# Will this change to a Trainium2 kernel pass its check?

The kernel runs 3 model parts in a row (f5, fnetb, gmlpl) on the 8 cores of one Trainium2 chip. It is written with Tile and Bass and kept as a source tree under src/, which a build step joins into one file. The check builds it, runs it in the instruction-level simulator with the race detector on, and compares the outputs with a reference. The source before the change passes.

## The change

~~~diff
--- a/src/f5/attention.py
+++ b/src/f5/attention.py
@@ -1,5 +1,6 @@
 from concourse import mybir
-from src.f5.config import E, KT, SCALE, T
+from src.common.warm import warm
+from src.f5.config import E, KT, SCALE, T, WARM_TOP
 ALU, ACTF, AX = mybir.AluOpType, mybir.ActivationFunctionType, mybir.AxisListType
 HALF = T // 2
 UNITS = 4
@@ -72,6 +73,7 @@
     ahead = iter([(n, i) for n in range(UNITS) for i in range(3)] + [None] * AHEAD)
     for _ in range(AHEAD):
         at.maximum(*next(ahead))
+        warm(nc, arena, consts, 4, WARM_TOP)
     q, v = late(nc, arena, s, b)
     for n in range(UNITS):
         at.row(n)
--- a/src/f5/config.py
+++ b/src/f5/config.py
@@ -5,5 +5,6 @@
 EPS = 1e-6
 SCALE = 0.125
 PER_CORE = D // CORES
-WARM_MOD, WARM_ROPE, WARM_MIX, WARM_NORM, WARM_END = 60, 12, 14, 16, 0
+WARM_MOD, WARM_ROPE, WARM_MIX, WARM_NORM, WARM_END = 60, 16, 30, 16, 12
+WARM_TOP = 3
 
--- a/src/fnetb/config.py
+++ b/src/fnetb/config.py
@@ -3,5 +3,5 @@
 KD, KF, SLOTS = D // 128, HALF_FF // 128, T // MINE
 EPS = 1e-6
 HALF_D = D // 2
-WARM_NORM, WARM_END = 14, (66, 66)
+WARM_NORM, WARM_END = 15, (74, 74)
 
--- a/src/fnetb/plan.py
+++ b/src/fnetb/plan.py
@@ -11,7 +11,7 @@
         self.up = [Cols(arena, region, f"fn_up{i}", [128, KD, HALF_FF], 2) for i, region in enumerate((first, second))]
         self.down = [Rows(arena, region, f"fn_down{i}", [128, KF, D], 2) for i, region in enumerate((first, second))]
         lay(Region(zones["f5"][0], 4096), ct_rows=([128, 2, SLOTS * 128], BF16), ct_turn=([128, 2, SLOTS, 128], BF16))
-        lay(Region(*zones["proj"]), rows=([1, 5 * D], BF16), ga=([128, D], BF16), gb=([128, D], BF16), bb=([128, D], BF16))
+        lay(Region(*zones["proj"]), rows=([128, 5 * D], BF16), ga=([128, D], BF16), gb=([128, D], BF16), bb=([128, D], BF16))
         lay(Region(*zones["act"]), x0=([128, SLOTS, D], BF16), uT=([128, KD, 2 * MINE], BF16), z=([128, D], F32), zn=([128, D], BF16),
             xT=([128, KD, MINE], BF16), hT=([128, KF, MINE], BF16), part0=([128, HALF_D], BF16), part1=([128, HALF_D], BF16),
             recv0=([128, HALF_D], BF16), recv1=([128, HALF_D], BF16), res=([128, D], F32))
--- a/src/fnetb/tables.py
+++ b/src/fnetb/tables.py
@@ -1,14 +1,15 @@
-def turn(nc, arena, s, f, consts, bank):
+def permute(nc, s, f):
     rows = f.ct_rows[:, :, :].rearrange("t w (a c u p) -> t w a u c p", a=2, c=8, u=2)
     for j in range(4):
         dst = f.ct_turn[:, :, j, :].rearrange("t w (c p) -> t w c p", c=8)
-        last = s.up("pool", nc.gpsimd.tensor_copy(dst, rows[:, :, 1 - j // 2, j % 2, :, :]))
-    s.wait(nc.tensor, last)
+        s.up("pool", nc.gpsimd.tensor_copy(dst, rows[:, :, 1 - j // 2, j % 2, :, :]))
+    s.keep(f.ct_rows[:, :, :], f.ct_turn[:, :, :, :], by="pool")
+def turn(nc, arena, s, f, consts, bank):
     for part in range(2):
         out = arena.bank16(bank + part, 512)
         for j in range(4):
             ins = nc.tensor.transpose(out[:, j * 128 : (j + 1) * 128], f.ct_turn[:, part, j, :], consts.eye)
         s.wait(nc.scalar, s.up("pe", ins))
         s.up("act", nc.scalar.mul(f.ct[:, :, part, :], out.rearrange("p (j t) -> p j t", j=4), (1.0, -1.0)[part]))
-    s.keep(f.ct_rows[:, :, :], f.ct_turn[:, :, :, :], f.ct[:, :, :, :], consts.all[:, :], *arena.banks(bank, bank + 1), by="pe act pool")
+    s.keep(f.ct_turn[:, :, :, :], f.ct[:, :, :, :], consts.all[:, :], *arena.banks(bank, bank + 1), by="pe act")
 
--- a/src/fnetb/vectors.py
+++ b/src/fnetb/vectors.py
@@ -2,7 +2,7 @@
 ROWS = ("g_a", "b_a", "b_down", "g_b", "b_b")
 def load(f, ins, i):
     names = [f"fnetb_b_m{i}down" if r == "b_down" else f"fnetb_{r}{i}" for r in ROWS]
-    return [(f.rows[:, n * D : (n + 1) * D], ins[name].unsqueeze(0)) for n, name in enumerate(names)]
+    return [(f.rows[0:1, n * D : (n + 1) * D], ins[name].unsqueeze(0)) for n, name in enumerate(names)]
 def spread(nc, arena, s, f, consts):
     read = []
     for n, (dst, parts) in enumerate(((f.ga, (0,)), (f.bab, (1, 2)), (f.gb, (3,)), (f.bb, (4,)))):
@@ -12,7 +12,7 @@
         for h in range(2):
             for part in parts:
                 at = part * D + h * HALF_D
-                last = nc.tensor.matmul(arena.bank(pair + h, HALF_D), consts.ones[0:1, :], f.rows[:, at : at + HALF_D], start=part == parts[0], stop=part == parts[-1])
+                last = nc.tensor.matmul(arena.bank(pair + h, HALF_D), consts.ones[:, :], f.rows[:, at : at + HALF_D], start=part == parts[0], stop=part == parts[-1])
         s.wait(nc.scalar, s.up("pe", last))
         src = arena.psum[pair // 2][:, :].rearrange("p (h c) -> p h c", h=2)[:, :, 0:HALF_D]
         read.append(s.up("act", nc.scalar.copy(dst[:, :].rearrange("p (h c) -> p h c", h=2), src), dst[:, :]))
--- a/src/schedule.py
+++ b/src/schedule.py
@@ -92,14 +92,16 @@
             stream.hold()
             stream.load(b.w_down.loads(ins["f5_w_down"]) + weights[0][0:1])
             scatter_columns(cc, b.mixR, b.mixT)
-        with sections.open("tables", "pe act pool") as s:
-            tables.turn(nc, arena, s, f, consts, 6)
+        with sections.open("permute", "pool") as s:
+            tables.permute(nc, s, f)
         keep_warm(nc, arena, sections, consts, 4, WARM_MIX)
         with open_to(tc, f.x0[:, :, :], f.xp[64:, :], sems=2) as cc:
             with sections.open("tail", "pe act dve pool") as s:
                 tail.run(nc, arena, s, b, consts, cols, stream)
+            nc.gpsimd.memset(f.rows[:, :], 0.0)
             stream.together(vectors.load(f, ins, 0))
             with sections.open("vectors0", "pe act") as s:
+                tables.turn(nc, arena, s, f, consts, 6)
                 vectors.spread(nc, arena, s, f, consts)
             keep_warm(nc, arena, sections, consts, 4, WARM_END)
             to_sibling(tc, cc, [(f.xp[64:, :], b.y[0:64, :])], 1)
~~~

## Review

The change splits the table permutation from turn, moves turn into vectors0, and adds warm calls, a memset of f.rows and a 128-row matmul in src/schedule.py and its helpers. What order of loads and sections does src/schedule.py set ahead of these places?

~~~text
$ cat -n src/schedule.py | sed -n '1,80p'
1	from concourse import bass, mybir
2	from src.common.arena import F32, Arena, Region
3	from src.common.columns import Columns
4	from src.common.consts import Consts
5	from src.common.exchange import gather_columns, gather_halves, open_to, scatter_columns, scatter_rows, share_tokens, stored_by_first, to_first, to_sibling
6	from src.common.section import Sections
7	from src.common.stream import Stream, chunks
8	from src.common.warm import keep_warm
9	from src.f5 import attention, front, modulate, project, tail
10	from src.f5.config import BLOCK, D, WARM_END, WARM_MIX, WARM_MOD
11	from src.f5.plan import Buffers
12	from src.fnetb import layer as fnet
13	from src.fnetb import loads, norm2, tables, vectors
14	from src.fnetb.config import WARM_END as FN_WARM_END
15	from src.fnetb.plan import Buffers as FnetBuffers
16	from src.gmlpl import gate, total
17	from src.gmlpl import norm as gm_norm
18	from src.gmlpl import project as gm_project
19	from src.gmlpl import tables as gm_tables
20	from src.gmlpl.config import MINE, WARM_PARTS
21	from src.gmlpl.plan import Buffers as GmlpBuffers
22	ORDERED = (mybir.EngineType.PE, mybir.EngineType.Activation, mybir.EngineType.DVE, mybir.EngineType.Pool, mybir.EngineType.SP)
23	K = 1024
24	ZONES = dict(ffn=(0, 64 * K), fnet=(64 * K, 54 * K), proj=(118 * K, 16 * K), front=(134 * K, 49 * K), f5=(183 * K, 15 * K + 512), small=(198 * K + 512, 512), const=(199 * K, 5 * K), ct=(204 * K, 2 * K), act=(158 * K, 25 * K))
25	def first_loads(nc, stream, b, early, cols, consts, ins):
26	    x = [(dst, chunks(ins["f5_x"][256 * (2 - i) : 256 * (3 - i), :])) for i, dst in enumerate(b.x.all())]
27	    cs = [(b.cs[:, i, 2 * a : 2 * a + 2, :], chunks(ins["f5_" + n][256 * (2 - a) : 256 * (3 - a), :])) for i, n in enumerate(("cos", "sin")) for a in range(3)]
28	    names = [("b_q", "f5_b_q"), ("b_k", "f5_b_k")] + [(f"{v}_a{i}", f"fnetb_{v}_a{i}") for i in (0, 1) for v in "gb"] + [("g_g", "gmlpl_g_a0"), ("g_b", "gmlpl_b_a0")]
29	    names += [("b_up", "f5_b_up"), ("b_up0", "fnetb_b_m0up"), ("b_up1", "fnetb_b_m1up")]
30	    stream.load([*consts.early(nc), x[0], x[1]])
31	    stream.together([early.load("cond", ins["f5_cond"][0, :]), early.load("b_mod", ins["f5_b_mod"])], nc.scalar)
32	    stream.together(cs)
33	    stream.together([cols.load(name, ins[src]) for name, src in names], nc.scalar)
34	    w_mod = b.w_mod.loads(ins["f5_w_mod"])
35	    stream.load([w_mod[0], x[2], w_mod[1]])
36	    stream.load([(dst[:, :, :], chunks(ins["f5_w_" + n])) for n, dst in (("q", b.wq), ("k", b.wk), ("v", b.wv))])
37	    stream.load([(b.bv[:, :], ins["f5_b_v"].partition_broadcast(128)), *consts.late(nc)])
38	def own_rows(b, ins, me):
39	    return [(b.x_own[BLOCK * i : BLOCK * (i + 1), :], ins["f5_x"][bass.ds(me * BLOCK + 256 * (2 - i), BLOCK), :]) for i in range(3)]
40	def blocks_of(out, rows, n):
41	    return [(out[256 * (n - 1 - k) : 256 * (n - k), :].rearrange("(c i) d -> i c d", i=BLOCK), rows[BLOCK * k : BLOCK * (k + 1), :, :]) for k in range(n)]
42	def gmlp_loads(stream, g, own, ins, me):
43	    w = ins["gmlpl_w_in0"]
44	    for row in (g.bv, g.bpos, g.bout):
45	        stream.tc.nc.gpsimd.memset(row[:, :], 0.0)
46	    wp = ins["gmlpl_w_pos0"].rearrange("(c u q) t -> u c q t", c=8, u=2)
47	    bp = ins["gmlpl_b_pos0"].rearrange("(c u q) o -> o u c q", c=8, u=2)
48	    stream.together([(g.wp_rows[:, u, :], wp[u]) for u in range(2)])
49	    stream.load([(g.w_v[:, :, :], chunks(w[:, bass.ds(me * MINE + 3072, MINE)])), (g.w_u[:, :, :], chunks(w[:, bass.ds(me * MINE, MINE)]))])
50	    stream.load([(g.bv[0:1, :], ins["gmlpl_b_in0"][bass.ds(me * MINE + 3072, MINE)].unsqueeze(0))])
51	    stream.load([own.load("b_u", ins["gmlpl_b_in0"][bass.ds(me * MINE, MINE)])])
52	    stream.load([(dst[:, :], ins["gmlpl_" + n].partition_broadcast(128)) for n, dst in (("g_s0", g.gs), ("b_s0", g.bs))])
53	    stream.together([(g.bpos[0:1, u * 128 : (u + 1) * 128], bp[:, u]) for u in range(2)])
54	    stream.load([(g.w_out[:, :, :], chunks(ins["gmlpl_w_out0"])), (g.bout[0:1, :], ins["gmlpl_b_out0"].unsqueeze(0))])
55	def run(tc, ins, outs):
56	    nc = tc.nc
57	    ins = {k: v[(slice(None),) * len(v.shape)] for k, v in ins.items()}
58	    outs = [v[:, :] for v in outs]
59	    arena = Arena(nc, 206 * K)
60	    const = Region(*ZONES["const"])
61	    consts = Consts(arena, const)
62	    early = Columns(arena, const, "early", [("cond", 8), ("b_mod", 6)])
63	    parts = [("b_q", 1), ("b_k", 1)] + [(f"{v}_a{i}", 6) for i in (0, 1) for v in "gb"]
64	    cols = Columns(arena, const, "vectors", parts + [("g_g", 8), ("g_b", 8), ("b_up", 16), ("b_up0", 12), ("b_up1", 12)])
65	    own = Columns(arena, const, "own", [("b_u", 3)])
66	    b = Buffers(arena, ZONES)
67	    f = FnetBuffers(arena, ZONES)
68	    g = GmlpBuffers(arena, ZONES, 36 * K)
69	    sections, stream = Sections(tc), Stream(tc)
70	    scratch = nc.dram_tensor("gate_rows", [48, 128], F32)
71	    weights = [loads.weights(f, ins, i) for i in range(2)]
72	    with tc.manual_schedule(engines=set(ORDERED)):
73	        first_loads(nc, stream, b, early, cols, consts, ins)
74	        with open_to(tc, b.mod[:, :, :]) as cc:
75	            with sections.open("front", "pe act dve pool") as s:
76	                front.run(nc, arena, s, b, consts, early, cols)
77	            gather_columns(cc, b.mod, b.mod_own)
78	            keep_warm(nc, arena, sections, consts, 7, WARM_MOD, cols=128, at=384)
79	        with open_to(tc, b.mixR[:, :, :]) as cc:
80	            stream.hold()
~~~

This is the second part of the same file, opened because the change's edits lie between lines 92 and 107. Which sections follow the tail, and which streams and keeps surround the vectors section?

~~~text
$ cat -n src/schedule.py | sed -n '80,150p'
80	            stream.hold()
81	            stream.load(b.w_o.loads(ins["f5_w_o"]) + b.w_up.loads(ins["f5_w_up"]))
82	            with sections.open("project", "pe act dve pool") as s:
83	                project.run(nc, arena, s, b, cols, consts, stream)
84	            nc.gpsimd.memset(b.rows[:, :], 0.0)
85	            stream.together([(b.rows[0:1, n * D : (n + 1) * D], ins[w].unsqueeze(0)) for n, w in enumerate(("f5_b_o", "f5_b_down"))])
86	            modulate.gates(nc, b, scratch)
87	            me = nc.sync.partition_id()
88	            stream.together(own_rows(b, ins, me))
89	            with sections.open("attention", "pe act dve pool") as s:
90	                attention.attend(nc, arena, b, consts, s, project.late)
91	            stream.together(loads.token_tables(f, ins, me, 2 * (me // 2) + (me + 1) % 2))
92	            stream.hold()
93	            stream.load(b.w_down.loads(ins["f5_w_down"]) + weights[0][0:1])
94	            scatter_columns(cc, b.mixR, b.mixT)
95	        with sections.open("tables", "pe act pool") as s:
96	            tables.turn(nc, arena, s, f, consts, 6)
97	        keep_warm(nc, arena, sections, consts, 4, WARM_MIX)
98	        with open_to(tc, f.x0[:, :, :], f.xp[64:, :], sems=2) as cc:
99	            with sections.open("tail", "pe act dve pool") as s:
100	                tail.run(nc, arena, s, b, consts, cols, stream)
101	            stream.together(vectors.load(f, ins, 0))
102	            with sections.open("vectors0", "pe act") as s:
103	                vectors.spread(nc, arena, s, f, consts)
104	            keep_warm(nc, arena, sections, consts, 4, WARM_END)
105	            to_sibling(tc, cc, [(f.xp[64:, :], b.y[0:64, :])], 1)
106	            share_tokens(cc, f.x0, b.y[0:64, :], block=True)
107	        nc.vector.tensor_copy(f.xp[0:64, :], b.y[0:64, :])
108	        with open_to(tc, b.y0[:, :, :], b.y0_rest[:, :, :], sems=2) as cc:
109	            to_first(tc, cc, lambda r: b.y0[:, r, :], b.y[:, :])
110	            to_first(tc, cc, lambda r: b.y0_rest[:, r, :], b.y_rest[:, :], 1)
111	        stream.together(vectors.load(f, ins, 1))
112	        stream.hold()
113	        stream.load(weights[0][1:])
114	        stream.hold(2)
115	        stream.load(weights[1][0:1])
116	        for i in range(2):
117	            with open_to(tc, f.recv0[:, :], f.recv1[:, :], sems=2, tied=False) as cc:
118	                with sections.open(f"fnet{i}", "pe act dve pool") as s:
119	                    fnet.run(nc, arena, s, f, cols, consts, i, stream)
120	                keep_warm(nc, arena, sections, consts, 2, FN_WARM_END[i])
121	                for h in range(2):
122	                    to_sibling(tc, cc, [(f.recv[h][0:64, :], f.part[h][64:, :]), (f.recv[h][64:, :], f.part[h][0:64, :])], h)
123	            if i == 0:
124	                with open_to(tc, f.x1[:, :, :]) as cc:
125	                    with sections.open("between", "dve pool") as s:
126	                        norm2.second_norm(nc, s, f, consts, 0, f.nx16[:, :], stream)
127	                    share_tokens(cc, f.x1, f.nx16[0:64, :])
128	                with sections.open("residual", "pool") as s:
129	                    norm2.residual(nc, s, f)
130	                with sections.open("vectors1", "pe act") as s:
131	                    vectors.spread(nc, arena, s, f, consts)
132	                stream.hold()
133	                stream.load(weights[1][1:])
134	                stored_by_first(tc, blocks_of(outs[0][:, 0:768], b.y0, 3) + blocks_of(outs[0][:, 768:], b.y0_rest, 3))
135	                stream.hold(2)
136	                gmlp_loads(stream, g, own, ins, me)
137	        with open_to(tc, g.xall[:, :, :], g.y1[:, :, :], sems=2) as cc:
138	            with sections.open("own", "dve pool") as s:
139	                gm_norm.own_rows(nc, s, g, consts, norm2.second_norm(nc, s, f, consts, 1, g.xcat[:, 0:768], stream))
140	            gather_halves(cc, g.xall, g.xn[:, :], block=True)
141	            to_first(tc, cc, lambda r: g.y1[:, r, :], g.xcat[0:64, 0:768], 1)
142	        with sections.open("wpos", "pe dve pool") as s:
143	            gm_tables.token_weights(nc, arena, s, g, own, consts, 7)
144	        with open_to(tc, g.vall[:, :, :]) as cc:
145	            with sections.open("project", "pe act dve") as s:
146	                gm_project.run(nc, arena, s, g, cols, own, consts)
147	            gather_columns(cc, g.vall, g.vst)
148	        with open_to(tc, g.recv0[:, :], g.recv1[:, :], sems=2) as cc:
149	            with sections.open("gate", "pe act dve pool") as s:
150	                gate.run(nc, arena, s, g, consts)
~~~

schedule.py line 6 imports Sections from src/common/section.py, and line 101 loads f.rows after the tail section. What do Sections, up, keep and wait do, and what does a section claim?

~~~text
$ cat -n src/common/section.py | sed -n '1,40p'
1	from contextlib import contextmanager
2	LINES = ("pe", "act", "dve", "pool", "dma")
3	class Section:
4	    def __init__(self, sems):
5	        self.sems, self.count, self.done, self.kept = sems, dict.fromkeys(sems, 0), {}, []
6	    def up(self, line, ins, *final):
7	        step = 16 if line == "dma" else 1
8	        self.count[line] += step
9	        ins.then_inc(self.sems[line], step)
10	        mark = (self.sems[line], self.count[line])
11	        if final:
12	            self.done.setdefault(mark, []).extend(final)
13	        return mark
14	    def wait(self, engine, *marks):
15	        for mark in marks:
16	            if mark is not None:
17	                engine.wait_ge(*mark)
18	    def keep(self, *tensors, by):
19	        self.kept.append((tensors, by))
20	    def close(self):
21	        for line, n in self.count.items():
22	            if n:
23	                self.done.setdefault((self.sems[line], n), [])
24	        for tensors, by in self.kept:
25	            for line in by.split():
26	                self.done[(self.sems[line], self.count[line])].extend(tensors)
27	class Sections:
28	    def __init__(self, tc):
29	        self.tc, self.turn = tc, dict.fromkeys(LINES, 0)
30	        self.sems = {line: [tc.alloc_semaphore(f"{line}_{i}") for i in range(2)] for line in LINES}
31	    @contextmanager
32	    def open(self, name, lines):
33	        sems = {}
34	        for line in lines.split():
35	            sems[line] = self.sems[line][self.turn[line] % 2]
36	            self.turn[line] += 1
37	        s = Section(sems)
38	        with self.tc.tile_critical(name=name, done=s.done):
39	            yield s
40	            s.close()
~~~

schedule.py line 11 imports the f5 buffers from src/f5/plan.py. Which f5 buffers share the proj zone and the first bytes of the f5 zone with f.rows, ct_rows and ct_turn?

~~~text
$ cat -n src/f5/plan.py | sed -n '1,33p'
1	from src.common.arena import BF16, F32, Region
2	from src.common.pieces import Cols, Rows
3	from src.f5.config import D, E, FF, KD, KF, KT, OWN, T
4	class Buffers:
5	    def __init__(self, arena, zones):
6	        def lay(region, **tensors):
7	            for name, (shape, dtype) in tensors.items():
8	                setattr(self, name, arena.place("f5_" + name, region.take(shape, dtype), shape, dtype))
9	        def rest(region):
10	            return Region(region.next, region.end - region.next)
11	        region = Region(*zones["ffn"])
12	        self.w_up = Cols(arena, region, "f5_w_up", [128, KD, FF], 4)
13	        self.w_down = Rows(arena, region, "f5_w_down", [128, KF, D], 4)
14	        self.w_o = Rows(arena, Region(*zones["proj"]), "f5_w_o", [128, KD, D], 2)
15	        front = Region(*zones["front"])
16	        lay(front, wq=([128, KD, 128], BF16), wk=([128, KD, 128], BF16), wv=([128, KD, 128], BF16), hT=([128, KD, T], BF16))
17	        region = rest(front)
18	        self.x = Rows(arena, region, "f5_x", [128, KT, D], 3)
19	        self.w_mod = Rows(arena, region, "f5_w_mod", [128, KD, 768], 2)
20	        lay(rest(front), qraw=([128, T], BF16), kraw=([128, T], BF16), rot=([128, T], BF16), rot2=([128, T], BF16),
21	            q0=([128, T], BF16), q1=([128, T], BF16), k0=([128, T], BF16), k1=([128, T], BF16),
22	            v=([128, KT, 2, E + 1], BF16), pT=([128, 2, KT, T // 2], BF16),
23	            mix=([128, KT, 128], BF16), mixT=([128, T], BF16), mixR=([128, KD, OWN], BF16))
24	        lay(rest(front), hidT=([128, KF, OWN], BF16), y=([OWN, 768], BF16), y_rest=([OWN, 256], BF16))
25	        lay(Region(*zones["front"]), rows=([128, 2 * D], BF16), x1=([OWN, D], F32), xn1=([OWN, D], BF16), h2T=([128, KD, OWN], BF16))
26	        lay(Region(*zones["f5"]), y0=([OWN, 8, 768], BF16))
27	        lay(Region(*zones["front"]), y0_rest=([OWN, 8, 256], BF16))
28	        lay(Region(zones["fnet"][0] + 4096, 3072), cos2=([128, KT, 128], BF16), sin2=([128, KT, 128], BF16))
29	        lay(Region(*zones["f5"]), cs=([128, 2, KT, 32], BF16), cosT=([128, T], BF16), sinT=([128, T], BF16), bv=([128, 128], BF16),
30	            x_own=([OWN, D], BF16), gates=([OWN, 2, D], F32),
31	            nbias=([128, KT, 1], F32), mod_own=([128, 6], F32), mod=([128, 8, 6], F32), modT=([48, 128], F32),
32	            silu=([128, 8], F32), silu16=([128, 8], BF16), stats=([128, KT, 2, 6], F32), mv=([128, KT, 2], F32),
33	            rstd=([128, KT, 1], F32), negmax16=([128, 2 * KT], BF16), rsum=([128, 3, 1], F32))
~~~

schedule.py line 7 imports Stream from src/common/stream.py. How do together, load and hold order DMA against the pool memset of f.rows?

~~~text
$ cat -n src/common/stream.py | sed -n '1,28p'
1	RING = 8
2	class Stream:
3	    def __init__(self, tc):
4	        self.tc, self.n = tc, 0
5	        self.ring = [tc.alloc_semaphore(f"load_{i}") for i in range(RING)]
6	        self.pace, self.steps = tc.alloc_semaphore("pace"), 0
7	    def load(self, loads, queue=None):
8	        queue = queue or self.tc.nc.sync
9	        for dst, src in loads:
10	            sem = self.ring[self.n % RING]
11	            with self.tc.tile_critical(name=f"load_{self.n}", done={(sem, 16): [dst.tensor.ap()]}):
12	                queue.dma_start(out=dst, in_=src).then_inc(sem, 16)
13	            self.n += 1
14	    def together(self, loads, queue=None):
15	        sem = self.ring[self.n % RING]
16	        whole = {dst.tensor.name: dst.tensor.ap() for dst, _ in loads}
17	        with self.tc.tile_critical(name=f"load_{self.n}", done={(sem, 16 * len(loads)): list(whole.values())}):
18	            for dst, src in loads:
19	                (queue or self.tc.nc.sync).dma_start(out=dst, in_=src).then_inc(sem, 16)
20	        self.n += 1
21	    def step(self, engine):
22	        engine.nop().then_inc(self.pace, 1)
23	        self.steps += 1
24	    def hold(self, ahead=1):
25	        with self.tc.tile_critical(name=f"hold_{self.steps + ahead}", done={}):
26	            self.tc.nc.sync.wait_ge(self.pace, self.steps + ahead)
27	def chunks(w):
28	    return w.rearrange("(k p) n -> p k n", p=128)
~~~

schedule.py line 4 imports Consts from src/common/consts.py; the matmul in spread now reads all rows of consts.ones. Which shape, type and values does ones have in each partition?

~~~text
$ cat -n src/common/consts.py | sed -n '1,46p'
1	import numpy as np
2	from concourse import mybir
3	from src.common.arena import BF16, F32
4	WIDTH = 400
5	def tables():
6	    eye = np.eye(128, dtype=np.float32)
7	    swap = np.zeros((128, 128), np.float32)
8	    even = np.arange(0, 128, 2)
9	    swap[even + 1, even] = -1.0
10	    swap[even, even + 1] = 1.0
11	    lower = np.tril(np.ones((128, 128), np.float32))
12	    stack = np.tile(np.eye(16, dtype=np.float32), (8, 1))
13	    return np.concatenate([eye, swap, lower, stack], axis=1)
14	def order():
15	    p = np.arange(128)
16	    token = 32 * (p // 16) + p % 16
17	    return np.stack([token, token + 16], axis=1).astype(np.float32), np.arange(256, dtype=np.float32)
18	class Consts:
19	    def __init__(self, arena, region):
20	        at = region.take
21	        self.raw = arena.place("eye32", at([128, 128], F32), [128, 128], F32)
22	        self.raw_rest = arena.place("tables32", at([128, WIDTH - 128], F32), [128, WIDTH - 128], F32)
23	        self.all = arena.place("tables", at([128, WIDTH], BF16), [128, WIDTH], BF16)
24	        self.ones = arena.place("ones", at([128, 128], BF16), [128, 128], BF16)
25	        self.order = arena.place("order", at([128, 2], F32), [128, 2], F32)
26	        self.index = arena.place("index", at([128, 256], F32), [128, 256], F32)
27	        self.minus_half = arena.place("minus_half", at([128, 1], F32), [128, 1], F32)
28	        self.eye = self.all[:, 0:128]
29	        self.swap = self.all[:, 128:256]
30	        self.lower = self.all[:, 256:384]
31	        self.stack = self.all[:, 384:400]
32	        self.eye32 = self.raw[:, :]
33	    def early(self, nc):
34	        eye, self.rest = nc.inline_tensor(tables()[:, :128].copy(), name="eye_f32"), nc.inline_tensor(tables()[:, 128:].copy(), name="tables_f32")
35	        return [(self.raw[:, :], eye[:, :])]
36	    def late(self, nc):
37	        token, index = (nc.inline_tensor(x, name=n) for x, n in zip(order(), ("order_f32", "index_f32")))
38	        return [(self.raw_rest[:, :], self.rest[:, :]), (self.order[:, :], token[:, :]), (self.index[:, :], index[:].partition_broadcast(128))]
39	    def fill(self, nc, s):
40	        self.ready = s.up("dve", nc.vector.tensor_copy(self.eye, self.raw[:, :]))
41	        self.filled = s.up("pool", nc.gpsimd.memset(self.minus_half[:, :], -0.5))
42	        s.up("pool", nc.gpsimd.memset(self.ones[:, :], 1.0))
43	        s.keep(self.ones[:, :], self.minus_half[:, :], by="pe dve pool")
44	    def fill_rest(self, nc, s):
45	        s.up("dve", nc.vector.tensor_copy(self.all[:, 128:], self.raw_rest[:, :]))
46	        s.keep(self.raw[:, :], self.raw_rest[:, :], self.all[:, :], by="pe dve")
~~~

What are the banks and the keep list at the end of spread in src/fnetb/vectors.py, for use with turn in one section?

~~~text
$ cat -n src/fnetb/vectors.py | sed -n '1,19p'
1	from src.fnetb.config import D, HALF_D
2	ROWS = ("g_a", "b_a", "b_down", "g_b", "b_b")
3	def load(f, ins, i):
4	    names = [f"fnetb_b_m{i}down" if r == "b_down" else f"fnetb_{r}{i}" for r in ROWS]
5	    return [(f.rows[:, n * D : (n + 1) * D], ins[name].unsqueeze(0)) for n, name in enumerate(names)]
6	def spread(nc, arena, s, f, consts):
7	    read = []
8	    for n, (dst, parts) in enumerate(((f.ga, (0,)), (f.bab, (1, 2)), (f.gb, (3,)), (f.bb, (4,)))):
9	        pair = 2 + 2 * (n % 2)
10	        if n >= 2:
11	            s.wait(nc.tensor, read[n - 2])
12	        for h in range(2):
13	            for part in parts:
14	                at = part * D + h * HALF_D
15	                last = nc.tensor.matmul(arena.bank(pair + h, HALF_D), consts.ones[0:1, :], f.rows[:, at : at + HALF_D], start=part == parts[0], stop=part == parts[-1])
16	        s.wait(nc.scalar, s.up("pe", last))
17	        src = arena.psum[pair // 2][:, :].rearrange("p (h c) -> p h c", h=2)[:, :, 0:HALF_D]
18	        read.append(s.up("act", nc.scalar.copy(dst[:, :].rearrange("p (h c) -> p h c", h=2), src), dst[:, :]))
19	    s.keep(f.rows[:, :], consts.ones[:, :], *arena.banks(2, 4), by="pe act")
~~~

The rows memset comes after the tail section on the pool, and f5/plan.py places w_o over f.rows in the proj zone. What does tail.run keep?

~~~text
$ cat -n src/f5/tail.py | sed -n '1,12p'
1	from src.common.norm import Norm
2	from src.f5 import ffn, norm2, oproj
3	from src.f5.config import EPS, OWN
4	def run(nc, arena, s, b, consts, cols, stream):
5	    norm = Norm(nc, s, EPS, b.stats[0:OWN, 0, :, :], b.mv[0:OWN, 0, :], b.rstd[0:OWN, 0, :], consts.minus_half[0:OWN, :])
6	    ready = oproj.project_out(nc, arena, s, b, consts, norm, stream)
7	    marks = norm2.second_norm(nc, arena, s, b, consts, norm, ready)
8	    hidden = ffn.up(nc, arena, s, b, cols, marks)
9	    ffn.down(nc, arena, s, b, consts, hidden, ready)
10	    s.keep(b.mixR[:, :, :], *b.w_up.all(), *b.w_down.all(), b.rows[:, :], b.x1[:, :], b.xn1[:, :], b.h2T[:, :, :], b.hidT[:, :, :],
11	           b.x_own[:, :], b.gates[:, :, :], b.mod[:, :, :], cols.cols[:, :], consts.all[:, :], consts.ones[:, :], *arena.banks(*range(8)), by="pe act dve")
12	    s.keep(b.stats[:, :, :, :], b.mv[:, :, :], b.rstd[:, :, :], b.nbias[:, :, :], consts.minus_half[:, :], by="pe act dve pool")
~~~

The two semaphores per line alternate in section.py line 35, so the rule on reuse matters. Where do the docs pages speak of tile_critical?

~~~text
$ grep -rnE 'tile_critical|manual_schedule|critical section' docs
(library or docs, not printed)
~~~

The docs grep pointed to 02-tile.md lines 118 to 176 for sections with done=. What are the rules on done marks, entry waits and reused semaphores?

~~~text
$ cat -n docs/trainium-docs/programming-models/02-tile.md | sed -n '116,192p'
(library or docs, not printed)
~~~

tail.py lines 10 to 12 do not name w_o, whose bytes f.rows takes over. Does oproj.project_out release both halves of w_o with a mark, and on which engine?

~~~text
$ cat -n src/f5/oproj.py | sed -n '1,30p'
1	from concourse import mybir
2	from src.common.warm import warm
3	from src.f5.config import D, KD, OWN, WARM_NORM
4	ALU = mybir.AluOpType
5	def rows_times(nc, out, at, lhsT, rhs, n, bias, ones, wait=None):
6	    for k in range(n):
7	        if wait:
8	            wait(k)
9	        nc.tensor.matmul(out, lhsT(k), rhs(k)[:, at], start=k == 0, stop=False)
10	    return nc.tensor.matmul(out, ones[:, 0:OWN], bias[:, at], start=False, stop=True)
11	def gated(nc, s, out, psum, gate, add, final=()):
12	    s.wait(nc.vector, s.up("dve", nc.vector.tensor_tensor(gate, psum, gate, ALU.mult)))
13	    return s.up("dve", nc.vector.tensor_tensor(out, gate, add, ALU.add), *final)
14	def project_out(nc, arena, s, b, consts, norm, stream):
15	    halves = []
16	    for h in range(2):
17	        at = slice(h * 512, (h + 1) * 512)
18	        out = arena.bank(h, 512, rows=OWN)
19	        halves.append(s.up("pe", rows_times(nc, out, at, lambda k: b.mixR[:, k, :], lambda k: b.w_o[k], KD, b.rows[:, 0:D], consts.ones), *(b.w_o.all() if h else ())))
20	        if h == 0:
21	            stream.step(nc.tensor)
22	    warm(nc, arena, consts, 4, WARM_NORM)
23	    marks = []
24	    for h in range(2):
25	        at = slice(h * 512, (h + 1) * 512)
26	        s.wait(nc.vector, halves[h])
27	        marks.append(gated(nc, s, b.x1[:, at], arena.bank(h, 512, rows=OWN), b.gates[:, 0, at], b.x_own[:, at]))
28	        s.wait(nc.vector, marks[h])
29	        norm.part(h, b.x1[:, at])
30	    return marks
~~~

oproj.py line 19 releases w_o on a PE mark. The plan.py files put w_o and the f.rows group in the proj zone. Which places over the whole of src/ use each zone name, so that the complete list of users of the proj, f5 and ct zones is known?

~~~text
$ grep -rnE 'zones\[|ZONES' src
src/gmlpl/plan.py:8:        lay(Region(behind, zones["ffn"][0] + zones["ffn"][1] - behind), w_v=([128, KD, MINE], BF16), w_u=([128, KD, MINE], BF16), w_out=([128, KF, D], BF16),
src/gmlpl/plan.py:11:        lay(Region(*zones["act"]), hT=([128, KD, T], BF16), v=([128, KT, MINE], BF16), vn=([128, KT, MINE], BF16), uT=([128, KF, T], BF16),
src/gmlpl/plan.py:13:        lay(Region(*zones["fnet"]), xcat=([128, D], BF16), xn=([ROWS, D], BF16), xall=([128, KT, D], BF16), recv0=([128, D], BF16), recv1=([128, D], BF16),
src/schedule.py:24:ZONES = dict(ffn=(0, 64 * K), fnet=(64 * K, 54 * K), proj=(118 * K, 16 * K), front=(134 * K, 49 * K), f5=(183 * K, 15 * K + 512), small=(198 * K + 512, 512), const=(199 * K, 5 * K), ct=(204 * K, 2 * K), act=(158 * K, 25 * K))
src/schedule.py:60:    const = Region(*ZONES["const"])
src/schedule.py:66:    b = Buffers(arena, ZONES)
src/schedule.py:67:    f = FnetBuffers(arena, ZONES)
src/schedule.py:68:    g = GmlpBuffers(arena, ZONES, 36 * K)
src/fnetb/plan.py:9:        first, second = Region(*zones["fnet"]), Region(*zones["ffn"])
src/fnetb/plan.py:13:        lay(Region(zones["f5"][0], 4096), ct_rows=([128, 2, SLOTS * 128], BF16), ct_turn=([128, 2, SLOTS, 128], BF16))
src/fnetb/plan.py:14:        lay(Region(*zones["proj"]), rows=([1, 5 * D], BF16), ga=([128, D], BF16), gb=([128, D], BF16), bb=([128, D], BF16))
src/fnetb/plan.py:15:        lay(Region(*zones["act"]), x0=([128, SLOTS, D], BF16), uT=([128, KD, 2 * MINE], BF16), z=([128, D], F32), zn=([128, D], BF16),
src/fnetb/plan.py:18:        lay(Region(*zones["front"]), _y0=([128, 2 * HALF_FF], BF16), x2=([128, D], F32), bab=([128, D], F32), _free=([128, D], F32),
src/fnetb/plan.py:20:        lay(Region(*zones["small"]), stats=([128, 2, 6], F32), mv=([128, 2], F32), rstd=([128, 1], F32), nbias=([128, 1], F32),
src/fnetb/plan.py:22:        self.ct = arena.place("fn_ct", zones["ct"][0], [128, SLOTS, 2, MINE], BF16)
src/f5/plan.py:11:        region = Region(*zones["ffn"])
src/f5/plan.py:14:        self.w_o = Rows(arena, Region(*zones["proj"]), "f5_w_o", [128, KD, D], 2)
src/f5/plan.py:15:        front = Region(*zones["front"])
src/f5/plan.py:25:        lay(Region(*zones["front"]), rows=([128, 2 * D], BF16), x1=([OWN, D], F32), xn1=([OWN, D], BF16), h2T=([128, KD, OWN], BF16))
src/f5/plan.py:26:        lay(Region(*zones["f5"]), y0=([OWN, 8, 768], BF16))
src/f5/plan.py:27:        lay(Region(*zones["front"]), y0_rest=([OWN, 8, 256], BF16))
src/f5/plan.py:28:        lay(Region(zones["fnet"][0] + 4096, 3072), cos2=([128, KT, 128], BF16), sin2=([128, KT, 128], BF16))
src/f5/plan.py:29:        lay(Region(*zones["f5"]), cs=([128, 2, KT, 32], BF16), cosT=([128, T], BF16), sinT=([128, T], BF16), bv=([128, 128], BF16),
~~~

The zone list shows proj in f5/plan.py line 14 and fnetb/plan.py line 14 alone, and w_o is released at oproj.py line 19. How the y0 signal follows local reads was not read outright; that point stays open, likely safe. Does the changed kernel pass the check?

## Verdict

1. The change moves turn into vectors0, splits off permute, zeroes f.rows before a 128-row matmul, and warms bank 4 more often.
2. f.rows takes 118K plus 7680 bytes (5 * 768 * 2), over w_o alone (zone grep). oproj.py line 19 releases w_o on a PE mark. Tile orders the memset as an alias access; the DMA (written after it, same tensor) waits for it. The memset needs nothing that SP sends later: no cycle seen.
3. Rows 1 to 127 must stay zero until vectors1. The second load writes row 0; proj has no other tenant. ga, gb and bb follow f.rows. ones is filled with 1.0 (consts.py line 42).
4. ct_turn: the dropped wait on PE is replaced by permute's pool mark; PE's keep is in vectors0. The tail uses x_own and gates, laid behind the 4096 bytes that ct_rows and ct_turn share.
5. y0 covers ct_turn in its first OWN partitions. Its open is written after vectors0, which keeps ct_turn by PE and ACT. That the ready signal waits for it was not read outright: open, likely safe, and the heaviest risk.
6. PSUM: turn uses banks 6 and 7, spread 2 to 5.
7. Semaphore turns change, but in sections with done= this core's increments of a listed semaphore are held back until the section before has reached its count (02-tile.md). permute counts 4 on the pool line.
8. The kernel likely passes.

Forecast: passes.

## The check

~~~text
tile_stack_f5_fnetb_gmlpl.py: 40 modules, 1349 lines
Relative error of output 0 in the simulator: 2.444e-03
Relative error of output 1 in the simulator: 4.543e-03
Relative error of output 2 in the simulator: 6.082e-03
1 passed
~~~

## What the pass rests on

The check passed with relative errors 2.444e-03, 4.543e-03 and 6.082e-03, so the changed kernel is safe in this run, but the pass does not say which line carries it. Does the widened matmul in spread depend on the memset of f.rows in src/schedule.py, with w_o's bytes below it?

The memset of f.rows gives rows 1 to 127 their zeros. The load writes row 0 alone, while spread now multiplies all 128 rows by ones and sums them. f.rows lies over the first part of w_o in the proj zone, at 118K. Without the memset, the matmul should read bytes of rows 1 to 127 that were last written through w_o, and the check on reads should stop there; if it did not, sums of weights would enter g_a and the other vectors and give wrong values.

~~~diff
--- a/src/schedule.py
+++ b/src/schedule.py
@@ -98,7 +98,6 @@
         with open_to(tc, f.x0[:, :, :], f.xp[64:, :], sems=2) as cc:
             with sections.open("tail", "pe act dve pool") as s:
                 tail.run(nc, arena, s, b, consts, cols, stream)
-            nc.gpsimd.memset(f.rows[:, :], 0.0)
             stream.together(vectors.load(f, ins, 0))
             with sections.open("vectors0", "pe act") as s:
                 tables.turn(nc, arena, s, f, consts, 6)
~~~

Bad read: the run should stop at the matmul in src/fnetb/vectors.py line 15, on f.rows bytes last written through w_o (likely as potentially conflicting with f5_w_o_0). Likely no deadlock and no race message.

~~~text
tile_stack_f5_fnetb_gmlpl.py: 40 modules, 1348 lines
E   concourse.bass_interp.WorkerFailure: Worker process crashed during simulation: 1 (exit code 1), 2 (exit code 1), 3 (exit code 1), 4 (exit code 1), 5 (exit code 1), 6 (exit code 1), 7 (exit code 1), 8 (exit code 1)
E   Worker 1 raised RuntimeError: Attempt to read data for sbuf tensor timed_kernel/fn_rows_179 (id: 92) accessed memory that's potentially conflicting with
E     - timed_kernel/f5_w_o_0_115 (debug: Some(OpDebugInfo(OpDebugInfoData { op_name: None, tensorizer_id: None, filename: Some("tile_stack_f5_fnetb_gmlpl.py"), lineno: Some(28), bass_funcname: Some("common_arena__Arena.place"), kernel_name: Some("test_tile_stack_f5_fnetb_gmlpl:timed_kernel"), 
E    [len(self.mem_ids) = 157]
E   caused by RuntimeError: in instruction I-1601: OpDebugInfo(OpDebugInfoData { op_name: None, tensorizer_id: None, filename: Some("tile_stack_f5_fnetb_gmlpl.py"), lineno: Some(1004), bass_funcname: Some("fnetb_vectors__spread"), kernel_name: Some("test_tile_stack_f5_fnetb_gmlpl:timed_kernel"), 
E   (The other workers' errors are in this exception's `raised`, and on stderr.)
1 failed
~~~

## Why

The changed src/fnetb/vectors.py loads row 0 of f.rows, but spread's matmul reads all 128 rows. In src/schedule.py the memset, written before that load, puts zeros in every row of f.rows, whose bytes overlay the first part of w_o. Without the memset, the run ended in spread on an fn_rows read "potentially conflicting with" f5_w_o_0; the version with the memset passed. This isolates the memset's presence, not its order against w_o's reads or the load. Nor do the runs isolate the move of turn into vectors0, the overlap of ct_turn with y0, or the added warm calls. In these versions, spread's matmul held where every row of f.rows that it read had been written through f.rows, and failed where it read 128 rows and only row 0 had been.

Read before the verdict: src/schedule.py:1-80, src/schedule.py:80-150, src/common/section.py:1-40, src/f5/plan.py:1-33, src/common/stream.py:1-28, src/common/consts.py:1-46, src/fnetb/vectors.py:1-19, src/f5/tail.py:1-12, docs/trainium-docs/programming-models/02-tile.md:116-192, src/f5/oproj.py:1-30.
